# Will this change to a Trainium2 kernel pass its check?

The kernel runs 3 model parts in a row (beit, qwen317, starcoder3) on the 8 cores of one Trainium2 chip. It is written with Tile and Bass and kept as a source tree under src/, which a build step joins into one file. The check builds it, runs it in the instruction-level simulator with the race detector on, and compares the outputs with a reference. The source before the change passes.

## The change

~~~diff
--- a/src/beit/fold.py
+++ b/src/beit/fold.py
@@ -32,6 +32,8 @@
     for j in range(FT):
         mm = nc.matmul(k.bank(3)[0:1, 128:256], b[:, j : j + 1], w[:, 2, j, :], start=j == 0, stop=j == FT - 1)
     mm.then_inc(s["w_b"], 1)
+def value_pe(k):
+    nc, s = k.nc.tensor, k.sem
     nc.wait_ge(s["w_d"], 4)
     nc.matmul(k.bank(2)[:, 0:128], k.sb("b_one")[0:1, :], k.sb("b_vrow")[0:1, :], start=True, stop=True).then_inc(s["w_b"], 1)
 def first_dve(k):
--- a/src/beit/ln1.py
+++ b/src/beit/ln1.py
@@ -76,7 +76,9 @@
             t.then_inc(s["l_tr"], 1)
         if i == 0:
             fold.bias_pe(k)
-            clock.spin(k, 7, 4)
+            clock.spin(k, 2, 4)
+        if i == 4:
+            fold.value_pe(k)
         if i == TILES:
             nc.wait_ge(s["w_d"], 5)
             consts.pe(k, 1)
--- a/src/common/consts.py
+++ b/src/common/consts.py
@@ -8,7 +8,7 @@
 WIDTH = tuple(sum(n for _, n in pack) for pack in PACKS)
 SEMS = ("c_pool", "c_d", "c_v0", "c_v1", "c_v2", "c_p")
 VECS = (7, 8, 9)
-PLACE = ((7, 0), (2, 0), (2, 64))
+PLACE = ((3, 600), (2, 0), (2, 64))
 MASKED = -1e30
 def rows():
     return [("ident", (128, 128), BF), ("flip", (128, 128), BF), ("pick", (128, 16), BF), ("spread", (128, 240), BF), ("ident32", (128, 128), F32), ("ones", (128, 128), BF),
--- a/src/main.py
+++ b/src/main.py
@@ -47,13 +47,13 @@
         k.sem = sems.take(tc, LOCAL, REMOTE)
         used = [n for n in plan.tensors if n not in (*second.FIRST_USED, *third.FIRST_USED)]
         end1, end2, end3 = (k.sem[f"end{n}"] for n in (1, 2, 3))
-        with tc.tile_critical(name="attention", done={(end1, 1): k.memory(used), (end1, 2): [k.y0_all[:, :]]}):
+        with tc.tile_critical(name="attention", done={(end1, 1): k.memory(used)}):
             first.sp(k)
             first.pe(k)
             first.act(k)
             first.dve(k)
             first.pool(k)
-        with tc.tile_critical(name="hidden", done={(end2, 1): k.memory(second.USED), (end2, 2): [k.y1_all[:, :]]}):
+        with tc.tile_critical(name="hidden", done={(end2, 1): k.memory(second.USED), (end2, 2): [k.y0_all[:, :], k.y1_all[:, :]]}):
             second.sp(k)
             second.pe(k)
             second.act(k)
--- a/src/sections/first.py
+++ b/src/sections/first.py
@@ -14,7 +14,7 @@
     k.nc.tensor.wait_ge(k.sem["c_pool"], 4)
     clock.spin(k, 3, 6)
     consts.pe(k, 0)
-    clock.spin(k, 3, 3)
+    clock.spin(k, 2, 3)
     b_ln1.pe(k)
     b_attn.pe(k)
     b_oproj.pe(k)
@@ -127,8 +127,6 @@
     q_qkv.value_pool(k, 1)
     for a in (0, 1):
         q_oproj.empty_pool(k, a)
-    for a in range(5):
-        b_tail.rows_pool(k, a)
     for a in (0, 1):
         q_oproj.norm_pool(k, a)
 def sp(k):
@@ -141,7 +139,4 @@
     for name, count in (("x_p", 4), ("t_a", 9), ("root", counts.ROOT_QMLP + 2), ("x_d", 6), ("h2_in0", 16)):
         k.nc.sync.wait_ge(k.sem[name], count)
     k.nc.sync.nop().then_inc(k.sem["end1"], 1)
-    for name, count in (("y0_in0", 32), ("y0_in1", 48)):
-        k.nc.sync.wait_ge(k.sem[name], count)
-    k.nc.sync.nop().then_inc(k.sem["end1"], 1)
 
--- a/src/sections/second.py
+++ b/src/sections/second.py
@@ -1,3 +1,4 @@
+from src.beit import tail as b_tail
 from src.beit.load import END as BEIT_END
 from src.common import mlp, stream
 from src.qwen import load as q_load
@@ -7,7 +8,7 @@
 from src.star import norm as s_norm
 Q, S = q_mlp.M, s_mlp.M
 FIRST_USED = ("q_recv", "q_y1T", "q_y1", "m_hid", "m_silu", "s_mom", "s_t", "s_h", "s_h_all", "s_wup", "s_wdown", "s_bd", "s_res", "s_part", "s_recv")
-USED = (*FIRST_USED, "ident", "pick", "ones32", "twos32", "eps5", "eps6", "warm", "vecs2", "q_h2_all", "q_wgu", "q_wdown", "q_part", "q_x1T",
+USED = (*FIRST_USED, "b_y0", "ident", "pick", "ones32", "twos32", "eps5", "eps6", "warm", "vecs2", "q_h2_all", "q_wgu", "q_wdown", "q_part", "q_x1T",
         "r_sq", "r_g", "r_tok", "r_rs")
 def pe(k):
     for u in (0, 1, 2):
@@ -65,6 +66,8 @@
     s_norm.norm_dve(k, 1)
     mlp.down_dve(k, S, 0)
 def pool(k):
+    for a in range(5):
+        b_tail.rows_pool(k, a)
     mlp.down_pool(k, Q, 0)
     s_norm.norm_pool(k, 0)
     mlp.down_pool(k, Q, 1)
@@ -80,7 +83,7 @@
     for name, count in (("m_ed", 7), ("m_ea", 7), ("f_p", 6)):
         sp.wait_ge(k.sem[name], count)
     sp.nop().then_inc(k.sem["end2"], 1)
-    for name, count in (("y1_in", 64),):
+    for name, count in (("y0_in0", 32), ("y0_in1", 48), ("y1_in", 64)):
         sp.wait_ge(k.sem[name], count)
     sp.nop().then_inc(k.sem["end2"], 1)
 
~~~

## Review

The change moves value_pe, the PLACE of the vector transposes, the spin banks and rows_pool with its end counts. In consts.py, who writes and who reads the PSUM place that moves from bank 7 to bank 3 column 600, and how wide is it?

~~~text
$ cat -n src/common/consts.py | sed -n '1,61p'
1	from concourse import mybir
2	from src.common.kit import ADD, BF, F32, FREE
3	PACKS = (
4	    (("beit_b_q", 1), ("beit_b_k", 1)),
5	    (("beit_g_m", 8), ("beit_b_m", 8), ("beit_b_up", 4), ("beit_b_down", 8), ("beit_ls_m", 8)),
6	    (("qwen317_g_a", 16), ("qwen317_g_m", 16), ("starcoder3_g_m", 24), ("starcoder3_b_m", 24), ("starcoder3_b_up", 6)),
7	)
8	WIDTH = tuple(sum(n for _, n in pack) for pack in PACKS)
9	SEMS = ("c_pool", "c_d", "c_v0", "c_v1", "c_v2", "c_p")
10	VECS = (7, 8, 9)
11	PLACE = ((7, 0), (2, 0), (2, 64))
12	MASKED = -1e30
13	def rows():
14	    return [("ident", (128, 128), BF), ("flip", (128, 128), BF), ("pick", (128, 16), BF), ("spread", (128, 240), BF), ("ident32", (128, 128), F32), ("ones", (128, 128), BF),
15	            *((f"vecs{p}", (128, w), F32) for p, w in enumerate(WIDTH)),
16	            ("mask", (128, 128), BF), ("warm", (128, 8), F32), ("ones32", (128, 1), F32), ("twos32", (128, 1), F32), ("eps6", (128, 1), F32), ("eps5", (128, 1), F32)]
17	def column(k, name, j, n=1):
18	    for p, pack in enumerate(PACKS):
19	        at = 0
20	        for other, count in pack:
21	            if other == name:
22	                return k.sb(f"vecs{p}")[:, at + j : at + j + n]
23	            at += count
24	    raise KeyError(name)
25	def loads(k, engine, p):
26	    at = 0
27	    for name, n in PACKS[p]:
28	        src = k.ins[name][:].rearrange("(j f) -> j f", f=128)
29	        engine.dma_start(out=k.sb(f"vec_rows{p}")[at : at + n, :], in_=src).then_inc(k.sem[f"c_v{p}"], 16)
30	        at += n
31	def pool(k):
32	    nc, s = k.nc.gpsimd, k.sem["c_pool"]
33	    for name in ("ident", "flip", "mask"):
34	        nc.memset(k.sb(name)[:], 0.0).then_inc(s, 1)
35	    differ, least = mybir.AluOpType.not_equal, mybir.AluOpType.is_ge
36	    for n, (name, step, base, op, fill) in enumerate((("ident", -1, 0, differ, 1.0), ("flip", 1, -127, differ, 1.0), ("mask", -1, 0, least, MASKED))):
37	        t = k.sb(name)[:]
38	        nc.wait_ge(s, n + 1)
39	        nc.affine_select(out=t, in_=t, pattern=[[step, 128]], compare_op=op, fill=fill, base=base, channel_multiplier=1).then_inc(s, 1)
40	def dve(k):
41	    nc, s = k.nc.vector, k.sem
42	    for name, value in (("eps6", 1e-6), ("eps5", 1e-5), ("ones", 1.0), ("ones32", 1.0), ("twos32", 2.0), ("spread", 0.0)):
43	        nc.memset(k.sb(name)[:], value).then_inc(s["c_d"], 1)
44	def turned(k, p):
45	    return k.bank_bf(PLACE[p][0])[:, PLACE[p][1] : PLACE[p][1] + WIDTH[p]]
46	def vecs_dve(k, p):
47	    k.nc.vector.wait_ge(k.sem["c_p"], 3 if p else 1)
48	    k.nc.vector.tensor_copy(k.sb(f"vecs{p}")[:], turned(k, p)).then_inc(k.sem["c_d"], 1)
49	def dve_late(k):
50	    nc, s, ident = k.nc.vector, k.sem, k.sb("ident")
51	    nc.wait_ge(s["c_pool"], 4)
52	    nc.tensor_copy(k.sb("ident32")[:], ident[:]).then_inc(s["c_d"], 1)
53	    with k.nc.allow_low_precision("sums of zeros and one 1 are exact"):
54	        nc.tensor_reduce(k.sb("pick")[:], ident[:].rearrange("p (r q) -> p q r", q=16), axis=FREE, op=ADD).then_inc(s["c_d"], 1)
55	    nc.wait_ge(s["c_d"], 11)
56	    nc.tensor_copy(k.sb("spread")[:, 112:128], k.sb("pick")[:]).then_inc(s["c_d"], 1)
57	def pe(k, p):
58	    nc, s, n = k.nc.tensor, k.sem, WIDTH[p]
59	    nc.wait_ge(s["c_pool"], 4)
60	    nc.wait_ge(s[f"c_v{p}"], 16 * len(PACKS[p]))
61	    nc.transpose(turned(k, p), k.sb(f"vec_rows{p}")[0:n, :], k.sb("ident")[0:n, 0:n]).then_inc(s["c_p"], 1)
~~~

In consts.py pe (lines 57 to 61) writes the transpose and vecs_dve (lines 46 to 48) copies it out after c_p; PACK 0 is two bf16 columns, now at bank 3 column 600. In fold.py, what do bias_pe and value_pe write, what do they wait on, and which counts of w_b and w_d do the readers use?

~~~text
$ cat -n src/beit/fold.py | sed -n '1,54p'
1	from src.beit import load
2	from src.beit.config import FT
3	from src.common import consts, stream
4	from src.common.consts import VECS, column
5	from src.common.kit import ACT, ADD, F32, MUL
6	SEMS = ("w_pool", "w_act", "w_b", "w_d")
7	ON_ACT = (1, 3, 5, 7)
8	def ready(k, engine, n=3):
9	    for m in range(n):
10	        stream.landed(k, engine, load.WQKV + m)
11	def scale_pool(k):
12	    nc, s = k.nc.gpsimd, k.sem
13	    nc.wait_ge(s["w_d"], 1)
14	    ready(k, nc)
15	    for j in range(FT):
16	        if j not in ON_ACT:
17	            nc.tensor_scalar(k.sb("b_wf")[:, :, j, :], k.sb("b_wqkv")[:, :, j, :], k.sb("b_g32")[:, j : j + 1], 0.0, MUL, ADD).then_inc(s["w_pool"], 1)
18	def scale_act(k):
19	    nc, s = k.nc.scalar, k.sem
20	    nc.wait_ge(s["w_d"], 1)
21	    ready(k, nc)
22	    for j in ON_ACT:
23	        nc.activation(k.sb("b_wf")[:, :, j, :], k.sb("b_wqkv")[:, :, j, :], ACT.Copy, scale=k.sb("b_g32")[:, j : j + 1]).then_inc(s["w_act"], 1)
24	def bias_pe(k):
25	    nc, s, w, b = k.nc.tensor, k.sem, k.sb("b_wqkv"), k.sb("b_gb")[:, 1, :]
26	    nc.wait_ge(s["w_d"], 1)
27	    ready(k, nc)
28	    for n in range(2):
29	        for j in range(FT):
30	            mm = nc.matmul(k.bank(3)[:, n : n + 1], w[:, n, j, :], b[:, j : j + 1], start=j == 0, stop=j == FT - 1)
31	    mm.then_inc(s["w_b"], 1)
32	    for j in range(FT):
33	        mm = nc.matmul(k.bank(3)[0:1, 128:256], b[:, j : j + 1], w[:, 2, j, :], start=j == 0, stop=j == FT - 1)
34	    mm.then_inc(s["w_b"], 1)
35	    nc.wait_ge(s["w_d"], 4)
36	    nc.matmul(k.bank(2)[:, 0:128], k.sb("b_one")[0:1, :], k.sb("b_vrow")[0:1, :], start=True, stop=True).then_inc(s["w_b"], 1)
37	def first_dve(k):
38	    nc, s = k.nc.vector, k.sem
39	    nc.wait_ge(s["b_ga"], 32)
40	    nc.memset(k.sb("b_one")[0:1, :], 1.0)
41	    nc.tensor_copy(k.sb("b_g32")[:], k.sb("b_gb")[:, 0, :]).then_inc(s["w_d"], 1)
42	def bias_dve(k):
43	    nc, s = k.nc.vector, k.sem
44	    nc.wait_ge(s["w_b"], 2)
45	    consts.vecs_dve(k, 0)
46	    nc.wait_ge(s["c_d"], VECS[0])
47	    nc.tensor_scalar(k.sb("b_q8")[:], k.bank(3)[:, 0:1], column(k, "beit_b_q", 0), 0.125, ADD, MUL).then_inc(s["w_d"], 1)
48	    nc.tensor_scalar(k.sb("b_kb")[:], k.bank(3)[:, 1:2], column(k, "beit_b_k", 0), 0.0, ADD, ADD).then_inc(s["w_d"], 1)
49	    nc.tensor_copy(k.sb("b_vrow")[0:1, :], k.bank(3)[0:1, 128:256]).then_inc(s["w_d"], 1)
50	def value_dve(k):
51	    nc, s = k.nc.vector, k.sem
52	    nc.wait_ge(s["w_b"], 3)
53	    stream.landed(k, nc, load.BV)
54	    nc.tensor_tensor(k.sb("b_bvb")[:], k.bank(2)[:, 0:128], k.sb("b_bv")[:], ADD).then_inc(s["w_d"], 1)
~~~

fold.py showed value_pe waiting w_d 4 and value_dve waiting w_b 3; here the order of the tensor engine inside ln1.py matters. Where do bias_pe, the spin and value_pe stand relative to the tile transposes, and which banks do those transposes use at i == 4?

~~~text
$ cat -n src/beit/ln1.py | sed -n '1,80p'
1	from src.beit import fold, load
2	from src.beit.config import FT, TILES
3	from src.common import clock, consts, stream
4	from src.common.counts import ROOT_LN1, STAT_LN1
5	from src.common.kit import ACT, ADD, MUL, SUB
6	SEMS = ("l_z", "l_st", "l_hn", "l_tr", "l_ev", "l_qk", "l_v", "l_qe", "l_ve")
7	def dve(k):
8	    nc, s = k.nc.vector, k.sem
9	    x, bn, mv = k.sb("b_x"), k.sb("b_bn"), k.sb("b_mv")
10	    for i in range(TILES + 4):
11	        if i < TILES:
12	            stream.landed(k, nc, load.X[i])
13	            for c in range(2):
14	                nc.bn_stats(out=bn[:, i, c, :], in_=x[:, i, c * 512 : (c + 1) * 512]).then_inc(s["l_st"], 1)
15	            nc.wait_ge(s["l_st"], 2 * i + 2)
16	            nc.bn_aggr(out=mv[:, i, :], in_=bn[:, i, :, :]).then_inc(s["stat"], 1)
17	        if i == 0:
18	            fold.first_dve(k)
19	            normalize(k, 0)
20	        if 2 <= i <= TILES:
21	            normalize(k, i - 1)
22	        if i == 3:
23	            fold.bias_dve(k)
24	        if i == 4:
25	            fold.value_dve(k)
26	        if i == TILES + 3:
27	            consts.vecs_dve(k, 1)
28	            consts.vecs_dve(k, 2)
29	        if i >= 4:
30	            n = i - 4
31	            nc.wait_ge(s["l_v"], n + 1)
32	            if n == 0:
33	                nc.wait_ge(s["w_d"], 5)
34	            nc.tensor_tensor(k.sb("b_v")[:, n, :], k.bank(6 + n % 2)[:, 0:128], k.sb("b_bvb")[:], ADD).then_inc(s["l_ve"], 1)
35	def normalize(k, n):
36	    nc, s, rs = k.nc.vector, k.sem, k.sb("b_rs")[:, n : n + 1]
37	    nc.wait_ge(s["root"], ROOT_LN1 + n + 1)
38	    nc.reciprocal(rs, rs).then_inc(s["flip"], 1)
39	    nc.wait_ge(s["flip"], ROOT_LN1 + n + 1)
40	    nc.tensor_scalar(k.sb("b_h")[:, n, :], k.sb("b_x")[:, n, :], k.sb("b_mv")[:, n, 0:1], rs, SUB, MUL).then_inc(s["l_hn"], 1)
41	def zeros_dve(k):
42	    for head in range(2):
43	        other = slice(64 - head * 64, 128 - head * 64)
44	        k.nc.vector.memset(k.sb("b_qT")[other, head, :], 0.0).then_inc(k.sem["l_z"], 1)
45	def act(k):
46	    nc, s, hT = k.nc.scalar, k.sem, k.sb("b_hT")
47	    for i in range(TILES + 3):
48	        if i < TILES:
49	            nc.wait_ge(s["stat"], STAT_LN1 + i + 1)
50	            nc.activation(k.sb("b_rs")[:, i : i + 1], k.sb("b_mv")[:, i, 1:2], ACT.Sqrt, bias=k.sb("eps6")[:]).then_inc(s["root"], 1)
51	        if i == 0:
52	            fold.scale_act(k)
53	        if 2 <= i <= TILES + 1:
54	            n = i - 2
55	            nc.wait_ge(s["l_tr"], n + 1)
56	            nc.activation(hT[:, :, n * 128 : (n + 1) * 128], k.bank_bf(n % 2).rearrange("p (j t) -> p j t", j=FT), ACT.Copy).then_inc(s["l_ev"], 1)
57	        if i >= 3:
58	            n = i - 3
59	            ps, at = k.bank(4 + n % 2), slice(n * 128, (n + 1) * 128)
60	            nc.wait_ge(s["l_qk"], 2 * n + 2)
61	            if n == 0:
62	                nc.wait_ge(s["w_d"], 3)
63	            for head in range(2):
64	                own = slice(head * 64, head * 64 + 64)
65	                nc.activation(k.sb("b_qT")[own, head, at], ps[own, 0:128], ACT.Identity, bias=k.sb("b_q8")[own], scale=0.125).then_inc(s["l_qe"], 1)
66	            nc.activation(k.sb("b_kT")[:, at], ps[:, 128:256], ACT.Identity, bias=k.sb("b_kb")[:]).then_inc(s["l_qe"], 1)
67	def pe(k):
68	    nc, s, h, hT, w = k.nc.tensor, k.sem, k.sb("b_h"), k.sb("b_hT"), k.sb("b_wf")
69	    for i in range(TILES + 1):
70	        if i < TILES:
71	            nc.wait_ge(s["l_hn"], i + 1)
72	            if i >= 2:
73	                nc.wait_ge(s["l_ev"], i - 1)
74	            for j in range(FT):
75	                t = nc.transpose(k.bank_bf(i % 2)[:, j * 128 : (j + 1) * 128], h[:, i, j::FT], k.sb("ident")[:])
76	            t.then_inc(s["l_tr"], 1)
77	        if i == 0:
78	            fold.bias_pe(k)
79	            clock.spin(k, 7, 4)
80	        if i == TILES:
~~~

ln1.py lines 20 to 25 run value_dve in pass 4 of the DVE before normalize(4), while pe at line 71 waits l_hn i+1 if i is below TILES. Hazards: a cycle at pass 4, bank 3 sharing, lost end1 cover of y0_all. The value of TILES decides whether line 71 holds at pass 4. Where is TILES set in src/beit, and with what number?

~~~text
$ grep -rnE . src/beit/config.py
1:T, D, HEADS, DH, FF = 640, 1024, 2, 64, 512
2:TILES, FT, MT = T // 128, D // 128, FF // 128
3:EPS = 1e-6
4:OWN = 80
5:ORDER = (3, 4, 0, 1, 2)
6:SLOT = {tile: a for a, tile in enumerate(ORDER)}
7:EARLY = 2
8:EARLY_ROWS = 16 * EARLY
~~~

TILES is 640 // 128, so 5: pass 4 of ln1.py pe is below TILES and line 71 asks l_hn 5, while DVE pass 4 has made normalize(0) to normalize(3) before value_dve. Who else in src increments or waits on l_hn, w_b, w_d, or calls these functions?

~~~text
$ grep -rnE 'l_hn|"w_b"|w_d"|normalize\(|value_pe|value_dve|bias_pe|bias_dve|ln1|first_dve' src
src/main.py:4:from src.beit import ln1 as b_ln1
src/main.py:31:LOCAL = [*stream.names(), *counts.SEMS, *consts.SEMS, *b_load.SEMS, *b_fold.SEMS, *b_ln1.SEMS, *b_attn.SEMS, *b_oproj.SEMS, *b_mlp.SEMS, *b_tail.SEMS,
src/sections/first.py:3:from src.beit import ln1 as b_ln1
src/sections/first.py:18:    b_ln1.pe(k)
src/sections/first.py:52:    b_ln1.act(k)
src/sections/first.py:81:    b_ln1.zeros_dve(k)
src/sections/first.py:82:    b_ln1.dve(k)
src/beit/fold.py:6:SEMS = ("w_pool", "w_act", "w_b", "w_d")
src/beit/fold.py:13:    nc.wait_ge(s["w_d"], 1)
src/beit/fold.py:20:    nc.wait_ge(s["w_d"], 1)
src/beit/fold.py:24:def bias_pe(k):
src/beit/fold.py:26:    nc.wait_ge(s["w_d"], 1)
src/beit/fold.py:31:    mm.then_inc(s["w_b"], 1)
src/beit/fold.py:34:    mm.then_inc(s["w_b"], 1)
src/beit/fold.py:35:    nc.wait_ge(s["w_d"], 4)
src/beit/fold.py:36:    nc.matmul(k.bank(2)[:, 0:128], k.sb("b_one")[0:1, :], k.sb("b_vrow")[0:1, :], start=True, stop=True).then_inc(s["w_b"], 1)
src/beit/fold.py:37:def first_dve(k):
src/beit/fold.py:41:    nc.tensor_copy(k.sb("b_g32")[:], k.sb("b_gb")[:, 0, :]).then_inc(s["w_d"], 1)
src/beit/fold.py:42:def bias_dve(k):
src/beit/fold.py:44:    nc.wait_ge(s["w_b"], 2)
src/beit/fold.py:47:    nc.tensor_scalar(k.sb("b_q8")[:], k.bank(3)[:, 0:1], column(k, "beit_b_q", 0), 0.125, ADD, MUL).then_inc(s["w_d"], 1)
src/beit/fold.py:48:    nc.tensor_scalar(k.sb("b_kb")[:], k.bank(3)[:, 1:2], column(k, "beit_b_k", 0), 0.0, ADD, ADD).then_inc(s["w_d"], 1)
src/beit/fold.py:49:    nc.tensor_copy(k.sb("b_vrow")[0:1, :], k.bank(3)[0:1, 128:256]).then_inc(s["w_d"], 1)
src/beit/fold.py:50:def value_dve(k):
src/beit/fold.py:52:    nc.wait_ge(s["w_b"], 3)
src/beit/fold.py:54:    nc.tensor_tensor(k.sb("b_bvb")[:], k.bank(2)[:, 0:128], k.sb("b_bv")[:], ADD).then_inc(s["w_d"], 1)
src/beit/ln1.py:6:SEMS = ("l_z", "l_st", "l_hn", "l_tr", "l_ev", "l_qk", "l_v", "l_qe", "l_ve")
src/beit/ln1.py:18:            fold.first_dve(k)
src/beit/ln1.py:19:            normalize(k, 0)
src/beit/ln1.py:21:            normalize(k, i - 1)
src/beit/ln1.py:23:            fold.bias_dve(k)
src/beit/ln1.py:25:            fold.value_dve(k)
src/beit/ln1.py:33:                nc.wait_ge(s["w_d"], 5)
src/beit/ln1.py:35:def normalize(k, n):
src/beit/ln1.py:40:    nc.tensor_scalar(k.sb("b_h")[:, n, :], k.sb("b_x")[:, n, :], k.sb("b_mv")[:, n, 0:1], rs, SUB, MUL).then_inc(s["l_hn"], 1)
src/beit/ln1.py:62:                nc.wait_ge(s["w_d"], 3)
src/beit/ln1.py:71:            nc.wait_ge(s["l_hn"], i + 1)
src/beit/ln1.py:78:            fold.bias_pe(k)
src/beit/ln1.py:81:            nc.wait_ge(s["w_d"], 5)
~~~

The grep is complete: l_hn rises at ln1.py line 40 alone, reached from lines 19 and 21, and w_b at fold.py lines 31, 34 and 36. The build could still refuse first. What do tile_critical, done and the used list in main.py cover for y0_all and b_y0?

~~~text
$ cat -n src/main.py | sed -n '1,70p'
1	from concourse import mybir
2	from src.beit import attn as b_attn
3	from src.beit import fold as b_fold
4	from src.beit import ln1 as b_ln1
5	from src.beit import load as b_load
6	from src.beit import mlp as b_mlp
7	from src.beit import oproj as b_oproj
8	from src.beit import plan as b_plan
9	from src.beit import tail as b_tail
10	from src.common import arena, consts, counts, mlp, sems, stream
11	from src.common.kit import BF, Kit
12	from src.common.layout import CONSTS, W1
13	from src.qwen import attn as q_attn
14	from src.qwen import load as q_load
15	from src.qwen import oproj as q_oproj
16	from src.qwen import plan as q_plan
17	from src.qwen import qkv as q_qkv
18	from src.star import mlp as s_mlp
19	from src.star import norm as s_norm
20	from src.sections import first, second, third
21	from src.star import plan as s_plan
22	ALL = ("core_a", "core_b", "hbm")
23	def input_shard_spec():
24	    spec = {f"beit_w_{n}": (None, ALL) for n in ("q", "k", "v", "up")}
25	    spec |= {f"beit_b_{n}": (ALL,) for n in ("q", "k", "v", "up")}
26	    spec |= {"beit_pos_bias": (ALL, None), "beit_w_down": (ALL, None)}
27	    spec |= {f"qwen317_w_{n}": (None, ALL) for n in ("q", "k", "v", "gate", "up")}
28	    spec |= {f"qwen317_w_{n}": (ALL, None) for n in ("o", "down")}
29	    spec |= {"starcoder3_w_up": (None, ALL), "starcoder3_b_up": (ALL,), "starcoder3_w_down": (ALL, None)}
30	    return spec
31	LOCAL = [*stream.names(), *counts.SEMS, *consts.SEMS, *b_load.SEMS, *b_fold.SEMS, *b_ln1.SEMS, *b_attn.SEMS, *b_oproj.SEMS, *b_mlp.SEMS, *b_tail.SEMS,
32	         *q_load.SEMS, *q_qkv.SEMS, *q_attn.SEMS, *q_oproj.SEMS, *mlp.SEMS, *s_norm.SEMS, *s_mlp.SEMS]
33	REMOTE = [*b_attn.REMOTE, *b_oproj.REMOTE, *b_mlp.REMOTE, *b_tail.REMOTE, *q_oproj.REMOTE, *mlp.REMOTE, *s_norm.REMOTE, *s_mlp.REMOTE]
34	def tile_stack_beit_qwen317_starcoder3_kernel(tc, ins, outs):
35	    nc = tc.nc
36	    base = -(-nc.sbuf_base // 32) * 32
37	    with nc.sbuf_tensor([128, arena.SIZE], mybir.dt.uint8) as slab:
38	        plan = arena.Arena(nc, slab, base, arena.psum_tensor(nc))
39	        rows, end = arena.stack(CONSTS, *consts.rows())
40	        assert end <= W1, end
41	        for part in (rows, b_plan.plan(), q_plan.plan(), s_plan.plan()):
42	            plan.place(part)
43	        k = Kit(tc, ins, outs, plan)
44	        k.y0_all = nc.dram_tensor("y0_all", [640, 1024], BF)
45	        k.y1_all = nc.dram_tensor("y1_all", [256, 2048], BF)
46	        k.y2_all = nc.dram_tensor("y2_all", [256, 3072], BF)
47	        k.sem = sems.take(tc, LOCAL, REMOTE)
48	        used = [n for n in plan.tensors if n not in (*second.FIRST_USED, *third.FIRST_USED)]
49	        end1, end2, end3 = (k.sem[f"end{n}"] for n in (1, 2, 3))
50	        with tc.tile_critical(name="attention", done={(end1, 1): k.memory(used), (end1, 2): [k.y0_all[:, :]]}):
51	            first.sp(k)
52	            first.pe(k)
53	            first.act(k)
54	            first.dve(k)
55	            first.pool(k)
56	        with tc.tile_critical(name="hidden", done={(end2, 1): k.memory(second.USED), (end2, 2): [k.y1_all[:, :]]}):
57	            second.sp(k)
58	            second.pe(k)
59	            second.act(k)
60	            second.dve(k)
61	            second.pool(k)
62	        nc.sync.dma_start(out=outs[1][:, :], in_=k.y1_all[:, :])
63	        nc.sync.dma_start(out=outs[0][:, :], in_=k.y0_all[:, :])
64	        with tc.tile_critical(name="last", done={(end3, 1): [*k.memory(third.USED), k.y2_all[:, :]]}):
65	            third.sp(k)
66	            third.pe(k)
67	            third.act(k)
68	            third.dve(k)
69	            third.pool(k)
70	        nc.sync.dma_start(out=outs[2][:, :], in_=k.y2_all[:, :])
~~~

main.py line 48 keeps each tensor out of the two FIRST_USED lists under end1. In tail.py, what does rows_pool write and count, and does anything in rows_pe or rows_act wait on it?

~~~text
$ cat -n src/beit/tail.py | sed -n '1,72p'
1	from src.beit.config import EARLY, FT, ORDER, TILES
2	from src.common import exchange, rows
3	from src.common.consts import column
4	from src.common.kit import ACT, ADD, MUL
5	SEMS = ("t_p", "t_d", "t_a", "t_g", "y_sent")
6	SUM = (1, 2, 5, 6, 7)
7	REMOTE = ("y_in0", "y_in1", "ss_in0", "ss_in1", "y0_in0", "y0_in1")
8	LAND = (16, 16, 16, 32, 48)
9	def reduce_pe(k, a):
10	    nc, s = k.nc.tensor, k.sem
11	    nc.wait_ge(s[f"d_in{min(a, EARLY)}"], LAND[a] if a < EARLY else LAND[TILES - 1])
12	    if a == 2:
13	        nc.wait_ge(s["d_ea"], TILES)
14	    if a > 2:
15	        nc.wait_ge(s["t_a"], a)
16	    for j in range(FT):
17	        mm = nc.matmul(bank(k, a)[:, j * 16 : (j + 1) * 16], k.sb("b_recv")[:, a, j * 128 : (j + 1) * 128], k.sb("pick")[:, 0:16], start=True, stop=True)
18	    mm.then_inc(s["t_p"], 1)
19	def bank(k, a):
20	    return k.bank((0, 1, 3, 4, 5)[a])
21	def reduce_dve(k, a):
22	    nc, s, tmp = k.nc.vector, k.sem, k.sb("b_ytmp")[:, a % 2, :, :]
23	    nc.wait_ge(s["t_p"], SUM[a])
24	    if a >= 2:
25	        nc.wait_ge(s["t_d"], 2 * a - 2)
26	    scale = k.sb("b_lsmT")[:].unsqueeze(2).to_broadcast([128, FT, 16])
27	    nc.tensor_tensor(tmp, bank(k, a)[:, 0:128].rearrange("p (j q) -> p j q", q=16), scale, MUL).then_inc(s["t_d"], 1)
28	    nc.wait_ge(s["t_d"], 2 * a + 1)
29	    nc.tensor_tensor(k.sb("b_y0T")[:, a, :], tmp.rearrange("p j q -> p (j q)"), k.sb("b_xbT")[:, a, :, :].rearrange("p j q -> p (j q)"), ADD).then_inc(s["t_d"], 1)
30	def square_act(k, a):
31	    nc, s = k.nc.scalar, k.sem
32	    nc.wait_ge(s["t_d"], 2 * a + 2)
33	    nc.activation(k.sb("b_ysq")[:, a, :], k.sb("b_y0T")[:, a, :], ACT.Square).then_inc(s["t_a"], 1)
34	def square_pe(k, a):
35	    nc, s = k.nc.tensor, k.sem
36	    nc.wait_ge(s["t_a"], a + 1)
37	    nc.wait_ge(s["d_ea" if a else "d_ed"], 3)
38	    for j in range(FT):
39	        mm = nc.matmul(k.bank(4 + a)[0:16, 0:1], k.sb("b_ysq")[:, a, j * 16 : (j + 1) * 16], k.sb("ones")[:, 0:1], start=j == 0, stop=j == FT - 1)
40	    mm.then_inc(s["t_p"], 1)
41	def square_out(k, a):
42	    nc, s = k.nc.scalar, k.sem
43	    nc.wait_ge(s["t_p"], a + 3)
44	    nc.activation(k.sb("q_ss")[:, a : a + 1], k.bank(4 + a)[0:16, 0:1], ACT.Copy).then_inc(s["t_a"], 1)
45	def gain_dve(k, a):
46	    nc, s = k.nc.vector, k.sem
47	    nc.wait_ge(s["t_d"], 2 * a + 2)
48	    out = k.sb("b_hg")[:, a, :].rearrange("p (n c) -> p n c", n=2)
49	    for n in range(2):
50	        op = nc.tensor_tensor(rows.tiles(out[:, n, :]), rows.tiles(k.sb("b_y0T")[:, a, :]), rows.each_token(column(k, "qwen317_g_a", 8 * n, 8), 8), MUL)
51	    op.then_inc(s["t_g"], 1)
52	def early_pool(k, a):
53	    k.nc.gpsimd.wait_ge(k.sem["t_g"], a + 1)
54	    exchange.spread(k, k.sb("q_h_all")[:, a, :, :], k.sb("b_hg")[:, a, :], "R p t -> S p R t", f"y_in{a}", "y_sent")
55	def square_pool(k, a):
56	    k.nc.gpsimd.wait_ge(k.sem["t_a"], a + 3)
57	    exchange.spread(k, k.sb("q_ss_all")[:, a : a + 1], k.sb("q_ss")[:, a : a + 1], "R q c -> S (R q) c", f"ss_in{a}", "y_sent")
58	def rows_pe(k, a):
59	    nc, s = k.nc.tensor, k.sem
60	    nc.wait_ge(s["t_d"], 2 * a + 2)
61	    nc.wait_ge(s["q_un"], 2)
62	    if a >= 2:
63	        nc.wait_ge(s["t_a"], a + 3)
64	    nc.transpose(k.bank_bf(a % 2)[:, 0:128], k.sb("b_y0T")[:, a, :], k.sb("ident")[:]).then_inc(s["t_p"], 1)
65	def rows_act(k, a):
66	    nc, s = k.nc.scalar, k.sem
67	    nc.wait_ge(s["t_p"], a + 8)
68	    nc.activation(k.sb("b_y0")[:, a, :], k.bank_bf(a % 2)[:, 0:128], ACT.Copy).then_inc(s["t_a"], 1)
69	def rows_pool(k, a):
70	    k.nc.gpsimd.wait_ge(k.sem["t_a"], a + 5)
71	    out = k.y0_all[ORDER[a] * 128 : ORDER[a] * 128 + 128, :]
72	    exchange.spread(k, out, k.sb("b_y0")[:, a, :], "R (j q) f -> S (R q) (j f)", f"y0_in{int(a >= EARLY)}", "sent", q=16)
~~~

rows_pool waits t_a a+5 and spreads b_y0 into y0_all with the semaphore named sent. In first.py, what stands on DVE, Pool and SP, and does the DVE call b_ln1.dve whole at line 82 with nothing that fills w_b?

~~~text
$ cat -n src/sections/first.py | sed -n '79,146p'
79	def dve(k):
80	    consts.dve(k)
81	    b_ln1.zeros_dve(k)
82	    b_ln1.dve(k)
83	    consts.dve_late(k)
84	    b_load.small_dve(k)
85	    b_attn.dve(k)
86	    b_oproj.dve(k)
87	    for a in range(5):
88	        b_mlp.down_dve(k, a)
89	        if a in (2, 3):
90	            b_tail.reduce_dve(k, a - 2)
91	            b_tail.gain_dve(k, a - 2)
92	    q_qkv.order_dve(k, 0)
93	    q_qkv.order_dve(k, 1)
94	    q_qkv.root_dve(k, 0)
95	    q_qkv.root_dve(k, 1)
96	    q_qkv.rotate_dve(k, 0)
97	    for a in (2, 3, 4):
98	        b_tail.reduce_dve(k, a)
99	    q_attn.turn_dve(k, 0)
100	    q_attn.soft_dve(k, 0)
101	    q_qkv.rotate_dve(k, 1)
102	    q_attn.norm_dve(k, 0)
103	    q_attn.weights_dve(k, 0)
104	    q_attn.turn_dve(k, 1)
105	    q_attn.soft_dve(k, 1)
106	    q_oproj.empty_dve(k, 0)
107	    q_attn.norm_dve(k, 1)
108	    q_attn.weights_dve(k, 1)
109	    q_oproj.empty_dve(k, 1)
110	    for a in (0, 1):
111	        q_oproj.rows_dve(k, a)
112	        q_oproj.norm_dve(k, a)
113	def pool(k):
114	    consts.pool(k)
115	    b_fold.scale_pool(k)
116	    b_oproj.residual_pool(k)
117	    b_attn.pool(k)
118	    b_oproj.pool(k)
119	    q_load.tables_pool(k)
120	    for a in range(5):
121	        b_mlp.down_pool(k, a)
122	        if a in (2, 3):
123	            b_tail.early_pool(k, a - 2)
124	        if a in (3, 4):
125	            b_tail.square_pool(k, a - 3)
126	    q_qkv.value_pool(k, 0)
127	    q_qkv.value_pool(k, 1)
128	    for a in (0, 1):
129	        q_oproj.empty_pool(k, a)
130	    for a in range(5):
131	        b_tail.rows_pool(k, a)
132	    for a in (0, 1):
133	        q_oproj.norm_pool(k, a)
134	def sp(k):
135	    stream.issue(k, b_load.first_loads(k), 0)
136	    consts.loads(k, k.nc.sync, 1)
137	    consts.loads(k, k.nc.sync, 2)
138	    stream.issue(k, b_load.loads(k, k.nc.sync.partition_id()), b_load.SMALL)
139	    q_load.small_sp(k)
140	    stream.issue(k, q_load.loads(k), b_load.END)
141	    for name, count in (("x_p", 4), ("t_a", 9), ("root", counts.ROOT_QMLP + 2), ("x_d", 6), ("h2_in0", 16)):
142	        k.nc.sync.wait_ge(k.sem[name], count)
143	    k.nc.sync.nop().then_inc(k.sem["end1"], 1)
144	    for name, count in (("y0_in0", 32), ("y0_in1", 48)):
145	        k.nc.sync.wait_ge(k.sem[name], count)
146	    k.nc.sync.nop().then_inc(k.sem["end1"], 1)
~~~

first.py line 82 runs ln1.dve in program order. The moved source b_y0 now is read later: where does plan.py place it, next to which other tensors?

~~~text
$ cat -n src/beit/plan.py | sed -n '1,25p'
1	from src.common.arena import stack
2	from src.common.kit import BF, F32
3	from src.common.layout import ACTS, TAIL, W1
4	def plan():
5	    weights, _ = stack(W1, ("b_toep", (128, 2, 1152), BF), ("b_wqkv", (128, 3, 8, 128), BF), ("b_wo", (128, 8, 1024), BF),
6	                       ("b_wup", (128, 8, 512), BF), ("b_wdown", (128, 4, 1024), BF))
7	    folded, _ = stack(W1 + 35_328, ("b_wf", (128, 3, 8, 128), BF), ("b_bvb", (128, 128), F32), ("b_vrow", (1, 128), F32), ("b_one", (1, 128), F32),
8	                      ("b_kb", (128, 1), F32))
9	    weights2, _ = stack(ACTS + 40_960, ("b_p", (128, 3, 640), BF))
10	    packs, _ = stack(ACTS + 55_296, ("vec_rows0", (128, 128), BF), ("vec_rows1", (128, 128), BF), ("vec_rows2", (128, 128), BF))
11	    first, _ = stack(ACTS, ("b_x", (128, 5, 1024), BF), ("b_hT", (128, 8, 640), BF))
12	    attn, end = stack(ACTS + 20_480, ("b_qT", (128, 2, 640), BF), ("b_kT", (128, 640), BF), ("b_v", (128, 5, 128), BF),
13	                      ("b_pT", (128, 2, 640), BF), ("b_mix", (128, 5, 128), BF), ("b_gb", (128, 2, 8), BF), ("b_g32", (128, 8), F32))
14	    assert end <= ACTS + 30_720
15	    ring, _ = stack(ACTS + 30_720, ("b_h", (128, 5, 1024), BF))
16	    mlp, _ = stack(ACTS, ("b_h2T_all", (128, 8, 8, 80), BF), ("b_recv", (128, 5, 1024), BF), ("b_part", (128, 5, 1024), BF),
17	                   ("b_hidT", (128, 4, 640), BF), ("b_h2", (80, 1024), BF), ("b_h2T", (128, 8, 80), BF))
18	    keep, end = stack(ACTS + 40_960, ("b_x1", (80, 1024), F32), ("b_xb", (80, 1024), F32), ("b_bo", (80, 1024), BF),
19	                      ("b_lsa", (80, 1024), BF), ("b_mixo", (80, 1024), BF), ("b_mixT", (128, 8, 80), BF), ("b_bv", (128, 128), BF),
20	                      ("b_xown", (80, 1024), BF), ("b_bn", (128, 5, 2, 6), F32), ("b_mv", (128, 5, 2), F32), ("b_rs", (128, 5), F32),
21	                      ("b_nmax", (128, 10), F32), ("b_sum", (128, 10), F32), ("b_rec", (128, 10), F32), ("b_q8", (128, 1), F32),
22	                      ("b_bdl", (128, 8), F32), ("b_lsmT", (128, 8), F32), ("b_xbT", (128, 5, 8, 16), F32), ("b_y0T", (128, 5, 128), BF),
23	                      ("b_ytmp", (128, 2, 8, 16), F32), ("b_ysq", (128, 2, 128), BF), ("b_y0", (128, 5, 128), BF))
24	    assert end <= TAIL, end - ACTS
25	    return weights + weights2 + packs + folded + first + attn + ring + mlp + keep
~~~

In the qwen plan, at which bases lie q_recv and q_y1, and can they touch the bytes of b_y0 while the moved sends still read it?

~~~text
$ cat -n src/qwen/plan.py | sed -n '1,24p'
1	from src.common import mlp
2	from src.common.arena import stack
3	from src.common.kit import BF, F32
4	from src.common.layout import ACTS, TAIL, W1, W2
5	def plan():
6	    weights, end = stack(W2, ("q_wqkv", (128, 16, 512), BF), ("q_wo", (128, 2, 2048), BF), ("q_wgu", (128, 3, 2, 16, 256), BF), ("q_wdown", (128, 6, 2048), BF))
7	    assert end == ACTS
8	    early, end = stack(TAIL, ("q_ss", (16, 2), F32), ("q_ss_all", (128, 2), F32), ("q_cs", (128, 2, 2, 64), BF), ("q_gn", (128, 2, 128), BF))
9	    attn, end = stack(W1, ("q_tab", (128, 2, 4, 3, 64), F32), ("q_un", (128, 2, 512), F32), ("q_rope", (128, 2, 4, 3, 64), F32), ("q_junk", (128, 3, 128), BF),
10	                      ("q_qk", (128, 2, 3, 128), BF), ("q_qkT", (128, 2, 3, 128), BF), ("q_v", (128, 2, 128), BF), ("q_p", (128, 2, 2, 256), BF),
11	                      ("q_pT", (128, 2, 4, 128), BF), ("q_mixT", (128, 2, 2, 128), BF), ("q_small", (128, 64), F32))
12	    assert end <= W1 + 27_136, end - W1
13	    handed, _ = stack(W1 + 27_136, ("b_hg", (128, 2, 256), BF))
14	    recv, end = stack(W1 + 35_328, ("q_recv_o", (128, 2, 2048), BF))
15	    assert end == W2
16	    recv2, _ = stack(W2, ("q_recv", (128, 2, 2048), BF))
17	    wide, _ = stack(ACTS, ("q_h_all", (128, 2, 8, 256), BF), ("q_h2_all", (128, 2, 8, 256), BF))
18	    turned = stack(ACTS + 8_192, ("q_hT0", (128, 16, 128), BF))[0] + stack(ACTS + 30_720, ("q_hT1", (128, 16, 128), BF))[0]
19	    part, _ = stack(ACTS + 30_720, ("q_part", (128, 2, 2048), BF))
20	    acts, end = stack(ACTS + 40_960, ("q_x1T", (128, 2, 256), F32), ("q_h2T", (128, 2, 256), BF), ("q_y1T", (128, 2, 256), BF), ("q_y1", (128, 2, 256), BF),
21	                      *mlp.ROWS, ("r_sq", (128, 2, 256), F32), ("r_g", (128, 2, 384), F32), ("r_tok", (128, 2, 64), F32), ("r_rs", (128, 2, 16), F32),
22	                      ("s_mom", (128, 2, 48), F32), ("s_h", (128, 2, 384), BF))
23	    assert end <= ACTS + 58_880, end - ACTS
24	    return weights + early + attn + handed + recv + recv2 + wide + turned + part + acts
~~~

b_y0 starts at ACTS+58_880 or later, as the eight tensors b_x1 to b_xown (4096+4096+2048+2048+2048+1280+256+2048 = 17_920) stand ahead of it from 40_960, past the qwen acts, asserted to end by 58_880. In clock.py, which bytes of a bank does a spin write and does it wait on or increment a semaphore that could break the cycle?

~~~text
$ cat -n src/common/clock.py | sed -n '1,4p'
1	def spin(k, bank, count):
2	    ident = k.sb("ident")[:]
3	    for _ in range(count):
4	        k.nc.tensor.matmul(k.bank(bank), ident, ident.unsqueeze(1).to_broadcast([128, 4, 128]), start=True, stop=True)
~~~

clock.py spins fill a whole bank with no semaphore, so they cannot break the cycle. The end1 map now lists 1 and first.py adds 1, while end2 lists 2 and adds 2. Does the changed kernel stop on the cycle in ln1, as those lines indicate?

## Verdict

1. The change moves value_pe from pass 0 to pass 4 of ln1.pe, vecs0 to bank 3, two spin calls to bank 2, and the y0 sends to the hidden section.
2. Before, w_b 3 came from pass 0, which needed w_d 4, given by bias_dve in DVE pass 3.
3. Now TILES = 640 // 128 = 5, so pass 4 of ln1.pe first waits l_hn 5 (line 71), and only then runs value_pe, the source of w_b 3 (fold.py line 36). DVE pass 4 runs normalize(3), bringing l_hn to 4, then value_dve waits w_b 3 (fold.py line 52). normalize(4), which gives l_hn 5 at line 40, stands in DVE pass 5, behind that wait. The grep shows no other increment of l_hn or w_b. PE and DVE wait on each other for ever. This risk weighs most and fires.
4. Bank 3: vecs0 takes bf16 columns 600 and 601, bytes 1200 to 1203; bias_pe takes bytes 0 to 7 and 512 to 1023. The spin between them is now in bank 2, and value_pe follows the bank 2 spins on PE. The effect of a start flag on other bytes of bank 3 was not read and stays open.
5. y0 sends: b_y0 begins beyond ACTS+58_880, past the qwen acts ending by 58_880; SP waits for y0_in before end2 reaches 2. Listed values match the added ones, so no refusal is seen. The race side of the sends is open but comes after the stop.

Forecast: deadlock.

## The check

~~~text
tile_stack_beit_qwen317_starcoder3.py: 36 modules, 1639 lines
E   concourse.bass_interp.DeadlockException: Deadlock detected!
Core 2 deadlocked waiting for Sem134 (l_ve), sem=0 is_ge 5 in I-1781
Core 2 deadlocked waiting for Sem124 (w_b), sem=2 is_ge 3 in I-1473
Core 2 deadlocked waiting for Sem134 (l_ve), sem=0 is_ge 1 in I-463
Core 2 deadlocked waiting for Sem131 (l_qk), sem=4 is_ge 6 in I-1226
Core 2 deadlocked waiting for Sem133 (l_qe), sem=6 is_ge 15 in I-260
(cores stuck: [0, 1, 2, 3, 4, 5, 6, 7]; every core's waits and its program are in check.log)
1 failed
~~~

## Finding the cause

The stop is a deadlock, but its lines name w_b 2 against 3 and l_ve 0 against 1, not l_hn, so the cycle may close a pass before the one in the trace. Which engines wait at I-463 and I-1473?

~~~text
$ grep -rnE 'I-463\b|I-1473\b|I-1781\b|I-1226\b|I-260\b' check.log
17: Core 2 deadlocked waiting for Sem134 (l_ve), sem=0 is_ge 5 in instruction I-1781
18: Core 2 deadlocked waiting for Sem124 (w_b), sem=2 is_ge 3 in instruction I-1473
19: Core 2 deadlocked waiting for Sem134 (l_ve), sem=0 is_ge 1 in instruction I-463
20: Core 2 deadlocked waiting for Sem131 (l_qk), sem=4 is_ge 6 in instruction I-1226
21: Core 2 deadlocked waiting for Sem133 (l_qe), sem=6 is_ge 15 in instruction I-260
2092: Core 5 deadlocked waiting for Sem134 (l_ve), sem=0 is_ge 5 in instruction I-1781
2093: Core 5 deadlocked waiting for Sem124 (w_b), sem=2 is_ge 3 in instruction I-1473
2094: Core 5 deadlocked waiting for Sem134 (l_ve), sem=0 is_ge 1 in instruction I-463
2095: Core 5 deadlocked waiting for Sem131 (l_qk), sem=4 is_ge 6 in instruction I-1226
2096: Core 5 deadlocked waiting for Sem133 (l_qe), sem=6 is_ge 15 in instruction I-260
2323: Core 1 deadlocked waiting for Sem134 (l_ve), sem=0 is_ge 5 in instruction I-1781
2324: Core 1 deadlocked waiting for Sem124 (w_b), sem=2 is_ge 3 in instruction I-1473
2325: Core 1 deadlocked waiting for Sem134 (l_ve), sem=0 is_ge 1 in instruction I-463
2326: Core 1 deadlocked waiting for Sem131 (l_qk), sem=4 is_ge 6 in instruction I-1226
2327: Core 1 deadlocked waiting for Sem133 (l_qe), sem=6 is_ge 15 in instruction I-260
2502: Core 6 deadlocked waiting for Sem134 (l_ve), sem=0 is_ge 5 in instruction I-1781
2503: Core 6 deadlocked waiting for Sem124 (w_b), sem=2 is_ge 3 in instruction I-1473
2504: Core 6 deadlocked waiting for Sem134 (l_ve), sem=0 is_ge 1 in instruction I-463
2505: Core 6 deadlocked waiting for Sem131 (l_qk), sem=4 is_ge 6 in instruction I-1226
2506: Core 6 deadlocked waiting for Sem133 (l_qe), sem=6 is_ge 15 in instruction I-260
4390: Core 3 deadlocked waiting for Sem134 (l_ve), sem=0 is_ge 5 in instruction I-1781
4391: Core 3 deadlocked waiting for Sem124 (w_b), sem=2 is_ge 3 in instruction I-1473
4392: Core 3 deadlocked waiting for Sem134 (l_ve), sem=0 is_ge 1 in instruction I-463
4393: Core 3 deadlocked waiting for Sem131 (l_qk), sem=4 is_ge 6 in instruction I-1226
4394: Core 3 deadlocked waiting for Sem133 (l_qe), sem=6 is_ge 15 in instruction I-260
(80 lines in all)
~~~

check.log shows I-463 as a PE matmul with l_ve 1 on psum_all+2048, which is bank 4 (4 x 512), so pass 3 with n 2, and I-1473 as DVE on w_b 3. The trace named pass 4 and l_hn; PE stops one pass earlier. Does value_pe in pass 3, ahead of that matmul, break the cycle?

The message shows DVE waiting w_b 3 with w_b at 2 (value_dve, fold.py) and PE waiting l_ve 1 with l_ve at 0 (I-463). In ln1.py pe, pass 3 has n = 2 and waits l_ve n - 1 = 1 before its matmuls. The first l_ve comes from DVE pass 4, but value_dve stands ahead of it there and waits w_b 3. The change placed value_pe, the third increment of w_b, under i == 4, behind that PE wait. ACT on l_qk 6, Pool on l_ve 5 and SP on l_qe 15 only follow. In pass 3 value_pe comes before the l_ve wait, and its needs are met: l_hn 4 from normalize(3), ahead of value_dve, and w_d 4 from bias_dve in DVE pass 3.

~~~diff
--- a/src/beit/ln1.py
+++ b/src/beit/ln1.py
@@ -77,7 +77,7 @@
         if i == 0:
             fold.bias_pe(k)
             clock.spin(k, 2, 4)
-        if i == 4:
+        if i == 3:
             fold.value_pe(k)
         if i == TILES:
             nc.wait_ge(s["w_d"], 5)
~~~

The deadlock should go and the check likely passes: PE reaches value_pe in pass 3, DVE gets w_b 3 and raises l_ve, and PE goes on. The unread effect of start flags on vecs0 in bank 3 and the moved y0 sends are the remaining risks.

~~~text
tile_stack_beit_qwen317_starcoder3.py: 36 modules, 1639 lines
Relative error of output 0 in the simulator: 3.366e-03
Relative error of output 1 in the simulator: 4.791e-03
Relative error of output 2 in the simulator: 5.373e-03
1 passed
~~~

## Why

In src/beit/ln1.py the change put value_pe, whose matmul gives the third w_b increment, under i == 4 on PE. In pass 3, PE waits for l_ve 1 before its matmuls. DVE makes the first l_ve increment in pass 4, after value_dve, which waits for w_b 3. The failed run printed both waits, with w_b at 2 and l_ve at 0. With only i == 4 changed to i == 3, the check passed.

The forecast of a deadlock held, but the trace placed PE at the l_hn 5 wait of pass 4; PE had already stopped in pass 3, on l_ve.

Before the change (inside bias_pe) and in the passing version, the matmul giving w_b 3 stood on PE ahead of the l_ve 1 wait; in the deadlocked version it stood behind that wait.

Read before the verdict: src/common/consts.py:1-61, src/beit/fold.py:1-54, src/beit/ln1.py:1-80, src/main.py:1-70, src/beit/tail.py:1-72, src/sections/first.py:79-146, src/beit/plan.py:1-25, src/qwen/plan.py:1-24, src/common/clock.py:1-4.
